# Will this change to a Trainium2 kernel pass its check?

The kernel runs 3 model parts in a row (bertl, olmo1, exaone) on the 8 cores of one Trainium2 chip. It is written with Tile and Bass and kept as a source tree under src/, which a build step joins into one file. The check builds it, runs it in the instruction-level simulator with the race detector on, and compares the outputs with a reference. The source before the change passes.

## The change

~~~diff
--- a/src/bertl/config.py
+++ b/src/bertl/config.py
@@ -5,7 +5,6 @@
 GROUPS = (("A", A), ("B", B))
 VECTORS = ("b_o", "b_down", "g_a", "b_a", "g_m", "b_m")
 SPREAD = VECTORS[2:]
-CHUNKS = {"A": ("A0", "A1"), "B": ("B0",)}
 def group(name):
     return A if name == "A" else B
 def pieces(name):
--- a/src/bertl/ffn.py
+++ b/src/bertl/ffn.py
@@ -1,31 +1,22 @@
-from src.bertl.config import CHUNKS, group, pieces
+from src.bertl.config import group, pieces
 from src.common import shares
 from src.common.base import ACT, P
 from src.common.order import end
-def up(k, name, chunk):
+def up(k, name):
     nc, t, g = k.nc, k.t, group(name)
     made, done = k.pe[0], k.ac[0]
-    hid, n, blocks = t[f"b_hid{name}"], 8 * g.tok, g.width // P
-    xg, last = t[f"b_xg{name}{chunk}"], chunk == len(CHUNKS[name]) - 1
-    tiles = [(q * blocks + 2 * chunk + b, b * P + q * g.tok) for b in range(2) for q in range(g.parts)]
-    def step(j, i):
-        kt, at = tiles[i]
-        return nc.tensor.matmul(k.bank[j][:, 0:n], t["b_wup"][:, kt, j::4], xg[:, :, at : at + g.tok], start=not chunk and not i, stop=last and i == len(tiles) - 1)
-    with k.section(f"b_up{name}{chunk}") as ends:
-        if last:
-            for j in range(4):
-                for i in range(len(tiles)):
-                    ins = step(j, i)
-                made.up(ins)
-                nc.scalar.wait_ge(made.sem, j + 1)
-                done.up(nc.scalar.activation(shares.by_piece(hid[:, j, :], g.tok // 16), shares.by_core(k.bank[j][:, 0:n], g.tok // 16), ACT.Gelu_apprx_tanh, bias=t["b_bup"][:, j : j + 1], scale=1.0))
-            end(ends, done, hid, t["b_bup"], *k.bank[0:4])
-        else:
-            made.up(step(0, 0))
-            for i, j in [(i, j) for i in range(len(tiles)) for j in range(4)][1:]:
-                ins = step(j, i)
+    hid, xg, n, blocks = t[f"b_hid{name}"], t[f"b_xg{name}"], 8 * g.tok, g.width // P
+    tiles = [(q * blocks + b, b * P + q * g.tok) for b in range(blocks) for q in range(g.parts)]
+    with k.section(f"b_up{name}") as ends:
+        for j in range(4):
+            for i, (kt, at) in enumerate(tiles):
+                ins = nc.tensor.matmul(k.bank[j][:, 0:n], t["b_wup"][:, kt, j::4], xg[:, :, at : at + g.tok], start=i == 0, stop=i == len(tiles) - 1)
+                if not i and not j:
+                    k.pe[1].up(ins)
             made.up(ins)
-            end(ends, made, *k.bank[0:4])
+            nc.scalar.wait_ge(made.sem, j + 1)
+            done.up(nc.scalar.activation(shares.by_piece(hid[:, j, :], g.tok // 16), shares.by_core(k.bank[j][:, 0:n], g.tok // 16), ACT.Gelu_apprx_tanh, bias=t["b_bup"][:, j : j + 1], scale=1.0))
+        end(ends, done, hid, t["b_bup"], *k.bank[0:4])
         end(ends, made, xg, t["b_wup"])
 def down(k, name, lo, hi):
     t, g, jobs = k.t, group(name), []
--- a/src/bertl/out.py
+++ b/src/bertl/out.py
@@ -1,4 +1,4 @@
-from src.bertl.config import CHUNKS, EPS, GROUPS, VECTORS, group, pieces
+from src.bertl.config import EPS, GROUPS, VECTORS, group, pieces
 from src.common import rows, shares, vectors
 from src.common.order import end
 BANKS = {"A": (0, 1, 2, 7), "B": (6, 4, 5)}
@@ -40,11 +40,9 @@
         end(ends, k.po[2], t["half"])
 def flip(k, name, g):
     t, ve = k.t, k.ve[3]
-    flips, outs = [k.bank[i] for i in BANKS[name][2:]], [t[f"b_x1t{n}"] for n in CHUNKS[name]]
+    flips, out = [k.bank[i] for i in BANKS[name][2:]], t[f"b_x1t{name}"]
     with k.section(f"b_flip{name}") as ends:
-        rows.flip(k, outs, t[f"b_x1{name}"][:], flips, g.width)
-        for i, out in enumerate(outs):
-            end(ends, ve, out, at=i + 1)
-        end(ends, ve, *flips)
+        rows.flip(k, out, t[f"b_x1{name}"][:], flips, g.width)
+        end(ends, ve, out, *flips)
         end(ends, k.pe[3], t[f"b_x1{name}"], t["ident"])
 
--- a/src/bertl/plan.py
+++ b/src/bertl/plan.py
@@ -29,8 +29,9 @@
             (f"b_st{n}", 98 * KB + (0 if a else 64), (P, 12), F32, "b_out", "o_out"),
             (f"b_y0{n}", 204 * KB + (0 if a else 1024), (P, g.width), BF, "b_close", "o_out"),
         ]
-    for i, n in enumerate(("A0", "A1", "B0")):
-        rows += [(f"b_x1t{n}", 94 * KB + 512 * (i + 1), (P, 256), BF, "b_out", "b_up"), (f"b_xg{n}", (51 + 4 * i) * KB, (P, 8, 256), BF, "b_out", "b_down")]
+    for n, at, to in (("A", 94 * KB + 512, 51), ("B", 95 * KB + 512, 59)):
+        width = 512 if n == "A" else 256
+        rows += [(f"b_x1t{n}", at, (P, width), BF, "b_out", "b_up"), (f"b_xg{n}", to * KB, (P, 8, width), BF, "b_out", "b_down")]
     for i, n in enumerate((*pieces("A"), *pieces("B"))):
         rows += [(f"b_{x}{n}", (at + 2 * i) * KB, (P, 1024), BF, "b_attend", "o_out" if n in pieces("B") else "b_close") for x, at in (("s", 69), ("g", 81))]
     return rows
--- a/src/common/rows.py
+++ b/src/common/rows.py
@@ -38,18 +38,18 @@
         ve.up(nc.vector.tensor_scalar(out, scratch, rstd, None, ALU.mult))
     else:
         ve.up(nc.vector.scalar_tensor_tensor(out, scratch, rstd, bias, ALU.mult, ALU.add))
-def flip(k, outs, src, banks, width, step=1):
+def flip(k, out, src, banks, width, step=1):
     nc, t, ve, pe = k.nc, k.t, k.ve[3], k.pe[3]
-    n = width // len(outs)
+    n = width // len(banks)
     after(nc.tensor, ve)
-    for i, (out, bank) in enumerate(zip(outs, banks)):
+    for i, bank in enumerate(banks):
         to = bank[:].bitcast(src.dtype)
         for j in range(n // 128):
             b = i * n // 128 + j
             block = src[:, b::step] if step > 1 else src[:, b * 128 : b * 128 + 128]
             ins = nc.tensor.transpose(to[:, j * 128 : j * 128 + 128], block, t["ident"][:])
         pe.up(ins)
-    for i, (out, bank) in enumerate(zip(outs, banks)):
-        nc.vector.wait_ge(pe.sem, pe.n - len(outs) + 1 + i)
-        ve.up(nc.vector.tensor_copy(out[:], bank[:].bitcast(src.dtype)[:, 0:n]))
+    for i, bank in enumerate(banks):
+        nc.vector.wait_ge(pe.sem, pe.n - len(banks) + 1 + i)
+        ve.up(nc.vector.tensor_copy(out[:, i * n : i * n + n], bank[:].bitcast(src.dtype)[:, 0:n]))
 
--- a/src/olmo1/attend.py
+++ b/src/olmo1/attend.py
@@ -31,29 +31,20 @@
     turned, scaled = k.ve[4], k.ve[3]
     po, ro = (bank[i][:].rearrange("p (h c) -> p h c", h=2) for i in (6, 2))
     with k.section("o_first") as ends:
-        made.up(qkv.project(k, 0, 0, bank[0], 0))
-        for chunk, h in ((0, 1), (1, 0), (1, 1)):
-            ins = qkv.project(k, 0, h, bank[h], chunk)
-            if chunk:
-                made.up(ins)
-        qkv.values(k, 0, 0, bank[2], 0)
+        for h in range(2):
+            made.up(qkv.project(k, 0, h, bank[h]))
         nc.tensor.wait_ge(raw.sem, 3)
         made.up(qkv.swap(k, bank[0], 0))
-        qkv.values(k, 0, 1, bank[2], 0)
+        qkv.values(k, 0, 0, bank[2])
         nc.tensor.wait_ge(raw.sem, 5)
         made.up(qkv.swap(k, bank[1], 1))
-        for v in range(2):
-            ins = qkv.values(k, 0, v, bank[2], 1)
-        made.up(ins)
-        for chunk in range(2):
-            ins = qkv.project(k, 1, 0, bank[3], chunk)
-        made.up(ins)
+        made.up(qkv.values(k, 0, 1, bank[2]))
+        made.up(qkv.project(k, 1, 0, bank[3]))
         nc.tensor.wait_ge(turned.sem, 6)
         score(k, soft, 0, 0)
         score(k, soft, 1, 1)
-        qkv.project(k, 1, 1, bank[5], 0)
+        made.up(qkv.project(k, 1, 1, bank[5]))
         soft.turn(0)
-        made.up(qkv.project(k, 1, 1, bank[5], 1))
         mix(k, soft, 0, 0, po, mixed)
         nc.tensor.wait_ge(*soft.copied_at(0))
         soft.turn(1)
@@ -64,15 +55,14 @@
                 ins = soft.spread(ro[:, h, u * P : (u + 1) * P], u, h)
         mixed.up(ins)
         mix(k, soft, 1, 1, po, mixed)
-        for chunk in range(2):
-            for v in range(2):
-                ins = qkv.values(k, 1, v, bank[7], chunk)
+        for v in range(2):
+            ins = qkv.values(k, 1, v, bank[7])
         made.up(ins)
         for h in range(2):
             nc.vector.wait_ge(raw.sem, 3 + 2 * h)
             if h:
                 after(nc.vector, turned)
-            qkv.turn(k, 0, h, bank[h], h, turned, (made.sem, 4 + h))
+            qkv.turn(k, 0, h, bank[h], h, turned, (made.sem, 3 + h))
         soft.best(0)
         soft.best(1)
         for u in range(2):
@@ -84,15 +74,15 @@
         raw.up(nc.scalar.activation(t["junk"][:], t["half"][:], ACT.Exp))
         end(ends, raw, t["junk"], t["half"])
         for h in range(2):
-            nc.scalar.wait_ge(made.sem, 2 + h)
+            nc.scalar.wait_ge(made.sem, 1 + h)
             qkv.keep(k, bank[h], h, raw)
-        nc.scalar.wait_ge(made.sem, 6)
+        nc.scalar.wait_ge(made.sem, 5)
         raw.up(nc.scalar.copy(t["o_v"][:, 0:2, :], bank[2][:].rearrange("p (t c) -> p t c", t=2)))
         soft.expo(0)
         soft.expo(1)
         nc.scalar.wait_ge(mixed.sem, 2)
         kept.up(nc.scalar.copy(t["o_r"][:], ro))
-        end(ends, made, t["o_ng0"], t["o_ng1"], *(t[f"o_raw{n}"] for n in "qkv"), t["swap"], bank[3], bank[5], bank[7])
+        end(ends, made, t["o_ng"], *(t[f"o_raw{n}"] for n in "qkv"), t["swap"], bank[3], bank[5], bank[7])
         end(ends, mixed, t["o_qk0"], t["o_qk1"], t["o_v"], t["o_p"], t["o_pT"], t["o_inv"], t["ident"], t["causal"])
         end(ends, soft.exped, *bank[0:2], t["o_sm"])
         end(ends, soft.copied, bank[4])
--- a/src/olmo1/enter.py
+++ b/src/olmo1/enter.py
@@ -15,9 +15,8 @@
 def flip(k):
     t, ve = k.t, k.ve[3]
     with k.section("o_enter_flip") as ends:
-        rows.flip(k, [t["o_nt0"], t["o_nt1"]], t["o_n0"][:], [k.bank[5], k.bank[6]], 512, step=4)
-        end(ends, ve, t["o_nt0"], at=1)
-        end(ends, ve, t["o_nt1"], k.bank[5], k.bank[6])
+        rows.flip(k, t["o_nt"], t["o_n0"][:], [k.bank[5], k.bank[6]], 512, step=4)
+        end(ends, ve, t["o_nt"], k.bank[5], k.bank[6])
         end(ends, k.pe[3], t["ident"], t["o_n0"])
 def residual(k):
     nc, t = k.nc, k.t
--- a/src/olmo1/ffn.py
+++ b/src/olmo1/ffn.py
@@ -3,40 +3,24 @@
 from src.common.order import after, end
 from src.common.shares import by_core, by_piece
 from src.olmo1.config import PARTS
-TILES = [[(4 * q + 2 * c + b, b * P + q * 32) for q in range(4) for b in range(2)] for c in range(2)]
-def step(k, name, n, j, bank, chunk, i):
-    kt, at = TILES[chunk][i]
-    w = k.t[f"o_w{n}{kt // 2}"][:, kt % 2, j * P : (j + 1) * P]
-    return k.nc.tensor.matmul(bank[:, 0:256], w, k.t[f"o_hg{name}{chunk}"][:, :, at : at + 32], start=not chunk and not i, stop=bool(chunk) and i == 7)
+TILES = [(4 * q + b, b * P + q * 32) for b in range(4) for q in range(4)]
 def project(k, name, n, j, bank):
-    for chunk in range(2):
-        for i in range(8):
-            ins = step(k, name, n, j, bank, chunk, i)
+    for i, (kt, at) in enumerate(TILES):
+        w = k.t[f"o_w{n}{kt // 2}"][:, kt % 2, j * P : (j + 1) * P]
+        ins = k.nc.tensor.matmul(bank[:, 0:256], w, k.t[f"o_hg{name}"][:, :, at : at + 32], start=i == 0, stop=i == 15)
     return ins
-def gates_begin(k, name):
-    made = k.pe[1]
-    with k.section(f"o_gates{name}0") as ends:
-        made.up(step(k, name, "g", 0, k.bank[0], 0, 0))
-        for i, j in [(i, j) for i in range(8) for j in range(4)][1:]:
-            ins = step(k, name, "g", j, k.bank[j], 0, i)
-        made.up(ins)
-        end(ends, made, *(k.t[f"o_wg{i}"] for i in range(0, 8, 2)), k.t[f"o_hg{name}0"], *k.bank[0:4])
-def gates(k, name):
+def gates(k, lo, hi):
     nc, t = k.nc, k.t
     made, acted = k.pe[0], k.ac[0]
-    with k.section(f"o_gates{name}1") as ends:
-        for j in range(8):
-            if j >= 4:
-                nc.tensor.wait_ge(acted.sem, j - 3)
-                made.up(project(k, name, "g", j, k.bank[j % 4]))
-            else:
-                for i in range(8):
-                    ins = step(k, name, "g", j, k.bank[j], 1, i)
-                made.up(ins)
-            nc.scalar.wait_ge(made.sem, j + 1)
+    with k.section(f"o_gates{lo}") as ends:
+        for j in range(lo, hi):
+            if j >= lo + 4:
+                nc.tensor.wait_ge(acted.sem, j - lo - 3)
+            made.up(project(k, "A", "g", j, k.bank[j % 4]))
+            nc.scalar.wait_ge(made.sem, j - lo + 1)
             acted.up(nc.scalar.activation(t["o_sgA"][:, j, :], k.bank[j % 4][:, 0:256], ACT.Silu))
-        end(ends, made, *(t[f"o_wg{i}"] for i in range(8)), t[f"o_hg{name}0"], t[f"o_hg{name}1"])
-        end(ends, acted, t["o_sgA"], *k.bank[0:4])
+        end(ends, made, *(t[f"o_wg{i}"] for i in range(8)), t["o_hgA"])
+        end(ends, acted, t["o_sgA"], *(k.bank[j % 4] for j in range(lo, min(hi, lo + 4))))
 def ups(k, name):
     nc, t = k.nc, k.t
     made, done = k.pe[0], k.ve[0]
@@ -47,7 +31,7 @@
             made.up(project(k, name, "u", j, k.bank[j % 4]))
             nc.vector.wait_ge(made.sem, j + 1)
             done.up(nc.vector.tensor_tensor(by_piece(t["o_hid"][:, j, :], 2), by_core(k.bank[j % 4][:, 0:256], 2), by_core(t["o_sgA"][:, j, :], 2), ALU.mult))
-        end(ends, made, t[f"o_hg{name}0"], t[f"o_hg{name}1"], *(t[f"o_wu{i}"] for i in range(8)))
+        end(ends, made, t[f"o_hg{name}"], *(t[f"o_wu{i}"] for i in range(8)))
         end(ends, done, t["o_sgA"], t["o_hid"], *k.bank[0:4])
 def gate_up(k, name, lo, hi):
     nc, t = k.nc, k.t
@@ -74,7 +58,7 @@
                     after(nc.vector, acted)
                 done.up(nc.vector.tensor_tensor(by_piece(hid[:, j, :], 2), by_core(bank[:, 0:256], 2), by_core(sg[:, j % 2, :], 2), ALU.mult))
         last = made["gu"[(hi - 1) % 2]]
-        end(ends, last, t[f"o_hg{name}0"], t[f"o_hg{name}1"])
+        end(ends, last, t[f"o_hg{name}"])
         for n in {n for n, _ in used}:
             end(ends, made[n], *(t[f"o_w{n}{i}"] for i in range(8)))
             end(ends, acted if n == "g" else done, sg, *(k.bank[b] for m, b in used if m == n))
--- a/src/olmo1/out.py
+++ b/src/olmo1/out.py
@@ -34,11 +34,9 @@
         end(ends, k.po[2], t["half"])
 def flip(k, name):
     t, ve = k.t, k.ve[3]
-    flips, outs = [k.bank[i] for i in BANKS[name][2:]], [t[f"o_ht{name}{c}"] for c in range(2)]
+    flips, out = [k.bank[i] for i in BANKS[name][2:]], t[f"o_ht{name}"]
     with k.section(f"o_flip{name}") as ends:
-        rows.flip(k, outs, t[f"o_h2{name}"][:], flips, 512, step=4)
-        for i, out in enumerate(outs):
-            end(ends, ve, out, at=i + 1)
-        end(ends, ve, *flips)
+        rows.flip(k, out, t[f"o_h2{name}"][:], flips, 512, step=4)
+        end(ends, ve, out, *flips)
         end(ends, k.pe[3], t[f"o_h2{name}"], t["ident"])
 
--- a/src/olmo1/plan.py
+++ b/src/olmo1/plan.py
@@ -6,8 +6,8 @@
     rows += [(f"o_cs{i}", (12 + i) * KB, (P, 4, P), BF, "start", "o_enter") for i in range(2)]
     rows += [("vec_a", 14 * KB, (P, 4, 4), BF, "start", "b_flip"), ("cols", 205 * KB + 512, (P, 16), F32, "b_flip", "b_down")]
     rows += [("o_cst", 194 * KB, (P, 2, 512), BF, "o_enter", "o_qkv")]
-    rows += [("o_n0", 96 * KB, (P, 512), BF, "b_close", "o_enter"), *((f"o_nt{i}", 97 * KB + 512 * i, (P, 256), BF, "b_close", "o_enter") for i in range(2))]
-    rows += [(f"o_ng{i}", (175 + 4 * i) * KB, (P, 8, 256), BF, "o_enter", "o_qkv") for i in range(2)]
+    rows += [("o_n0", 96 * KB, (P, 512), BF, "b_close", "o_enter"), ("o_nt", 97 * KB, (P, 512), BF, "b_close", "o_enter")]
+    rows += [("o_ng", 175 * KB, (P, 8, 512), BF, "o_enter", "o_qkv")]
     rows += [("o_rope", 3 * KB, (P, 4, 2, 256), BF, "o_qkv", "o_attend")]
     rows += [(f"o_qk{h}", (188 + 2 * h) * KB, (P, 2, 512), BF, "o_qkv", "o_attend") for h in range(2)]
     rows += [("o_v", 192 * KB, (P, 4, 256), BF, "o_qkv", "o_attend")]
@@ -31,8 +31,8 @@
             (f"o_yd{n}", (202 + i) * KB, (P, 512), BF, "o_enter", "o_out"),
             (f"o_x1{n}", (175 + 2 * i) * KB, (P, 512), F32, "o_out", "o_close" + n),
             (f"o_h2{n}", (179 + i) * KB, (P, 512), BF, "o_out", "o_ffnA"),
-            *((f"o_ht{n}{c}", (181 + i) * KB + 512 * c, (P, 256), BF, "o_out", "o_ffnA") for c in range(2)),
-            *((f"o_hg{n}{c}", ((184 if i else 167) + 4 * c) * KB, (P, 8, 256), BF, "e_keys" if i else "o_out", "o_upB" if i else "o_ffnA") for c in range(2)),
+            (f"o_ht{n}", (181 + i) * KB, (P, 512), BF, "o_out", "o_ffnA"),
+            (f"o_hg{n}", (184 if i else 167) * KB, (P, 8, 512), BF, "e_keys" if i else "o_out", "o_upB" if i else "o_ffnA"),
             (f"o_st{n}", 205 * KB + 832 + 64 * i, (P, 12), F32, "o_out", "o_out"),
         ]
     rows += [("o_y1A", 164 * KB, (P, 512), BF, "o_closeA", "end"), ("o_allA", 51 * KB, (P, 8, 512), BF, "o_downB", "end")]
--- a/src/olmo1/qkv.py
+++ b/src/olmo1/qkv.py
@@ -1,20 +1,18 @@
 from src.common.base import ACT, ALU, P
 from src.olmo1.config import SCALE
-def tiles(chunk):
-    return [(4 * q + 2 * chunk + b, b * 128 + q * 64) for b in range(2) for q in range(2)]
-def project(k, g, h, bank, chunk):
+TILES = [(4 * q + b, b * 128 + q * 64) for b in range(4) for q in range(2)]
+def project(k, g, h, bank):
     for i, n in enumerate("qk"):
-        for j, (kt, at) in enumerate(tiles(chunk)):
-            x = k.t[f"o_ng{chunk}"][:, :, at + 32 * g : at + 32 * g + 32]
-            w = k.t[f"o_raw{n}"][:, kt, 128 * h : 128 * h + 128]
-            ins = k.nc.tensor.matmul(bank[:, 256 * i : 256 * i + 256], w, x, start=not chunk and not i and not j, stop=bool(chunk) and j == 3, skip_group_check=True)
+        for j, (kt, at) in enumerate(TILES):
+            w, x = k.t[f"o_raw{n}"][:, kt, 128 * h : 128 * h + 128], k.t["o_ng"][:, :, at + 32 * g : at + 32 * g + 32]
+            ins = k.nc.tensor.matmul(bank[:, 256 * i : 256 * i + 256], w, x, start=not i and not j, stop=j == 7, skip_group_check=True)
     return ins
-def values(k, g, v, bank, chunk):
-    for j, (kt, at) in enumerate(tiles(chunk)):
+def values(k, g, v, bank):
+    for j, (kt, at) in enumerate(TILES):
         for r in range(4):
-            x = k.t[f"o_ng{chunk}"][:, 4 * v + r, at + 32 * g : at + 32 * g + 32]
+            x = k.t["o_ng"][:, 4 * v + r, at + 32 * g : at + 32 * g + 32]
             to = bank[32 * r : 32 * r + 32, v * 256 : v * 256 + 256]
-            ins = k.nc.tensor.matmul(to, x, k.t["o_rawv"][:, kt, :], start=not chunk and not v and not j, stop=bool(chunk) and j == 3, skip_group_check=True)
+            ins = k.nc.tensor.matmul(to, x, k.t["o_rawv"][:, kt, :], start=not v and not j, stop=j == 7, skip_group_check=True)
     return ins
 def keep(k, bank, ring, count):
     for i, scale in enumerate((SCALE, 1.0)):
--- a/src/schedule.py
+++ b/src/schedule.py
@@ -31,10 +31,11 @@
     e_qkv.tables(k)
     b_loads.hidden(k, gate=(k.pe[2], 3))
     b_loads.own(k)
+    e_loads.past(k, "k", 0, 2)
     bridge(k, 7, 14)
     b_flip.run(k)
     out, got = ({n: [t[f"b_{x}{p}"] for p in pieces(n)] for n in "AB"} for x in "sg")
-    with meeting(k, [*got["A"], *got["B"], *(t[f"b_xg{c}"] for c in ("A0", "A1", "B0"))], sems=5) as m:
+    with meeting(k, [*got["A"], *got["B"], t["b_xgA"], t["b_xgB"]], sems=4) as m:
         b_attend.run(k)
         b_out.project(k, "A")
         scatter(m, 0, got["A"], out["A"])
@@ -49,34 +50,30 @@
         b_out.norm(k, "A", A)
         b_out.add(k, "B")
         b_out.flip(k, "A", A)
-        for i in range(2):
-            gather(m, 2 + i, t[f"b_xgA{i}"][:], t[f"b_x1tA{i}"][:])
+        gather(m, 2, t["b_xgA"][:], t["b_x1tA"][:])
         b_out.norm(k, "B", B)
         b_out.flip(k, "B", B)
-        gather(m, 4, t["b_xgB0"][:], t["b_x1tB0"][:])
+        gather(m, 3, t["b_xgB"][:], t["b_x1tB"][:])
     b_out.spread(k, ("g_m", "b_m"))
     o_fold.run(k, "q")
     bridge(k, 3, 6)
-    o_loads.projections(k, "kv", gate=(k.pe[0], 1))
+    o_loads.projections(k, "kv", gate=(k.pe[1], 1))
     o_loads.output(k)
-    e_loads.past(k, "k", 0, 2)
-    with meeting(k, [*got["A"], *got["B"], t["o_ng0"], t["o_ng1"]], sems=5) as m:
-        b_ffn.up(k, "A", 0)
-        b_ffn.up(k, "A", 1)
+    with meeting(k, [*got["A"], *got["B"], t["o_ng"]], sems=4) as m:
+        b_ffn.up(k, "A")
         for i in (0, 2):
             b_ffn.down(k, "A", i, i + 2)
             scatter(m, i // 2, got["A"][i : i + 2], out["A"][i : i + 2])
-        b_ffn.up(k, "B", 0)
+        b_ffn.up(k, "B")
         o_fold.run(k, "k")
         e_loads.past(k, "k", 2, 4, gate=(k.pe[3], 1))
-        o_loads.down(k, 0, 3)
+        o_loads.hidden(k, "g", (0, 1))
         b_close.run(k, "A")
         b_ffn.down(k, "B", 0, 1)
         o_enter.norm(k)
         b_ffn.down(k, "B", 1, 2)
         o_enter.flip(k)
-        for c in range(2):
-            gather(m, 3 + c, t[f"o_ng{c}"][:], t[f"o_nt{c}"][:])
+        gather(m, 3, t["o_ng"][:], t["o_nt"][:])
         scatter(m, 2, got["B"], out["B"])
     o_fold.run(k, "v")
     o_tables.run(k)
@@ -85,21 +82,20 @@
 def olmo1(k):
     t = k.t
     o_loads.gain(k)
-    o_loads.down(k, 3, 8, gate=(k.pe[3], 2))
-    o_loads.hidden(k, "g", range(8))
+    o_loads.hidden(k, "g", range(2, 8), gate=(k.pe[3], 1))
     out, got = ({n: [t[f"o_{x}{n}{h}"] for h in range(2)] for n in "AB"} for x in "sg")
-    with meeting(k, [*got["A"], *got["B"], t["o_hgA0"], t["o_hgA1"]], sems=4) as m:
+    with meeting(k, [*got["A"], *got["B"], t["o_hgA"]], sems=3) as m:
         o_attend.first(k)
         o_out.project(k, "A")
         scatter(m, 0, got["A"], out["A"])
         o_attend.second(k)
         o_attend.unit(k, 2)
         o_out.spread(k)
+        o_loads.down(k, 0, 2, gate=(k.pe[1], 1))
         o_out.add(k, "A")
         o_out.norm(k, "A")
         o_out.flip(k, "A")
-        for c in range(2):
-            gather(m, 2 + c, t[f"o_hgA{c}"][:], t[f"o_htA{c}"][:])
+        gather(m, 2, t["o_hgA"][:], t["o_htA"][:])
         o_attend.unit(k, 3)
         o_out.project(k, "B")
         scatter(m, 1, got["B"], out["B"])
@@ -107,19 +103,21 @@
     b_close.run(k, "B")
     e_keys.run(k, 0, 8)
     e_attend.clear(k)
-    o_ffn.gates_begin(k, "A")
+    o_ffn.gates(k, 0, 3)
     o_out.add(k, "B")
     o_loads.hidden(k, "u", range(8))
+    o_loads.down(k, 2, 8)
     e_loads.queries(k)
     e_loads.past(k, "v", 0, 4)
-    with meeting(k, [t["o_hgB0"], t["o_hgB1"], *y0.values()]) as m:
+    with meeting(k, [t["o_hgB"], *y0.values()]) as m:
+        o_ffn.gates(k, 3, 4)
         o_out.norm(k, "B")
-        o_ffn.gates(k, "A")
+        o_ffn.gates(k, 4, 6)
         o_out.flip(k, "B")
-        for c in range(2):
-            gather(m, c, t[f"o_hgB{c}"][:], t[f"o_htB{c}"][:])
+        o_ffn.gates(k, 6, 8)
+        gather(m, 0, t["o_hgB"][:], t["o_htB"][:])
         for i, n in enumerate("AB"):
-            gather(m, 2 + i, y0[n][:, :, :], t[f"b_y0{n}"][:])
+            gather(m, 1 + i, y0[n][:, :, :], t[f"b_y0{n}"][:])
     o_ffn.ups(k, "A")
     store_y0(k, y0)
 def shares_of(k, name):
~~~

## Review

The diff changes the schedule of loads and gathers: down loads move later, past keys move before the meeting, and gate pe[1] replaces pe[0]. What order do loads, sections and meetings have in src/schedule.py before the change?

~~~text
$ cat -n src/schedule.py | sed -n '1,80p'
1	from src.bertl import attend as b_attend, close as b_close, ffn as b_ffn, flip as b_flip, loads as b_loads, out as b_out
2	from src.bertl import plan as b_plan
3	from src.bertl.config import A, B, GROUPS, pieces
4	from src.common import consts
5	from src.common.base import BF
6	from src.common.exchange import gather, gather_rows, meeting, scatter
7	from src.common.first import Stores
8	from src.common.warm import bridge
9	from src.exaone import attend as e_attend, ffn as e_ffn, keys as e_keys, loads as e_loads, out as e_out
10	from src.exaone import plan as e_plan, qkv as e_qkv
11	from src.olmo1 import attend as o_attend, close as o_close, enter as o_enter, ffn as o_ffn, fold as o_fold, loads as o_loads, out as o_out
12	from src.olmo1 import plan as o_plan, qkv as o_qkv, tables as o_tables
13	from src.olmo1.config import PARTS
14	LIFE = ["start", "b_flip", "b_qkv", "b_attend", "b_out", "b_up", "b_down", "b_close", "o_enter", "o_qkv", "o_attend", "o_out", "e_keys"]
15	LIFE += ["o_ffnA", "o_closeA", "e_qkv", "e_attend", "e_flip", "e_mix", "e_out", "e_norm", "e_ffn", "e_close", "o_upB", "o_downB", "o_closeB", "end"]
16	def place(k, arena):
17	    for table in (consts.table("start", "end"), b_plan.table(), o_plan.table(), e_plan.table()):
18	        arena.place(table, LIFE)
19	def run(k):
20	    bertl(k)
21	    olmo1(k)
22	    group_b(k)
23	def bertl(k):
24	    t = k.t
25	    b_loads.first(k)
26	    k.stores = Stores(k)
27	    consts.make(k.nc, t)
28	    b_loads.vectors(k)
29	    o_loads.first(k)
30	    e_loads.first(k)
31	    e_qkv.tables(k)
32	    b_loads.hidden(k, gate=(k.pe[2], 3))
33	    b_loads.own(k)
34	    bridge(k, 7, 14)
35	    b_flip.run(k)
36	    out, got = ({n: [t[f"b_{x}{p}"] for p in pieces(n)] for n in "AB"} for x in "sg")
37	    with meeting(k, [*got["A"], *got["B"], *(t[f"b_xg{c}"] for c in ("A0", "A1", "B0"))], sems=5) as m:
38	        b_attend.run(k)
39	        b_out.project(k, "A")
40	        scatter(m, 0, got["A"], out["A"])
41	        b_out.project(k, "B")
42	        scatter(m, 1, got["B"], out["B"])
43	        o_tables.columns(k)
44	        b_out.spread(k, ("g_a", "b_a"))
45	        b_out.residual(k)
46	        o_loads.projections(k, "q", gate=(k.pe[0], 1))
47	        bridge(k, 5, 4)
48	        b_out.add(k, "A")
49	        b_out.norm(k, "A", A)
50	        b_out.add(k, "B")
51	        b_out.flip(k, "A", A)
52	        for i in range(2):
53	            gather(m, 2 + i, t[f"b_xgA{i}"][:], t[f"b_x1tA{i}"][:])
54	        b_out.norm(k, "B", B)
55	        b_out.flip(k, "B", B)
56	        gather(m, 4, t["b_xgB0"][:], t["b_x1tB0"][:])
57	    b_out.spread(k, ("g_m", "b_m"))
58	    o_fold.run(k, "q")
59	    bridge(k, 3, 6)
60	    o_loads.projections(k, "kv", gate=(k.pe[0], 1))
61	    o_loads.output(k)
62	    e_loads.past(k, "k", 0, 2)
63	    with meeting(k, [*got["A"], *got["B"], t["o_ng0"], t["o_ng1"]], sems=5) as m:
64	        b_ffn.up(k, "A", 0)
65	        b_ffn.up(k, "A", 1)
66	        for i in (0, 2):
67	            b_ffn.down(k, "A", i, i + 2)
68	            scatter(m, i // 2, got["A"][i : i + 2], out["A"][i : i + 2])
69	        b_ffn.up(k, "B", 0)
70	        o_fold.run(k, "k")
71	        e_loads.past(k, "k", 2, 4, gate=(k.pe[3], 1))
72	        o_loads.down(k, 0, 3)
73	        b_close.run(k, "A")
74	        b_ffn.down(k, "B", 0, 1)
75	        o_enter.norm(k)
76	        b_ffn.down(k, "B", 1, 2)
77	        o_enter.flip(k)
78	        for c in range(2):
79	            gather(m, 3 + c, t[f"o_ng{c}"][:], t[f"o_nt{c}"][:])
80	        scatter(m, 2, got["B"], out["B"])
~~~

Lines 62 and 72 show the past keys load and down load before the change; the order at 81 on is not shown yet. Which sections and loads follow in src/schedule.py, including those whose hunks move the down loads and the gates?

~~~text
$ cat -n src/schedule.py | sed -n '80,158p'
80	        scatter(m, 2, got["B"], out["B"])
81	    o_fold.run(k, "v")
82	    o_tables.run(k)
83	    o_enter.residual(k)
84	    bridge(k, 7, 16)
85	def olmo1(k):
86	    t = k.t
87	    o_loads.gain(k)
88	    o_loads.down(k, 3, 8, gate=(k.pe[3], 2))
89	    o_loads.hidden(k, "g", range(8))
90	    out, got = ({n: [t[f"o_{x}{n}{h}"] for h in range(2)] for n in "AB"} for x in "sg")
91	    with meeting(k, [*got["A"], *got["B"], t["o_hgA0"], t["o_hgA1"]], sems=4) as m:
92	        o_attend.first(k)
93	        o_out.project(k, "A")
94	        scatter(m, 0, got["A"], out["A"])
95	        o_attend.second(k)
96	        o_attend.unit(k, 2)
97	        o_out.spread(k)
98	        o_out.add(k, "A")
99	        o_out.norm(k, "A")
100	        o_out.flip(k, "A")
101	        for c in range(2):
102	            gather(m, 2 + c, t[f"o_hgA{c}"][:], t[f"o_htA{c}"][:])
103	        o_attend.unit(k, 3)
104	        o_out.project(k, "B")
105	        scatter(m, 1, got["B"], out["B"])
106	    y0 = {n: k.nc.dram_tensor(f"y0{n}", [8, 128, g.width], BF) for n, g in GROUPS}
107	    b_close.run(k, "B")
108	    e_keys.run(k, 0, 8)
109	    e_attend.clear(k)
110	    o_ffn.gates_begin(k, "A")
111	    o_out.add(k, "B")
112	    o_loads.hidden(k, "u", range(8))
113	    e_loads.queries(k)
114	    e_loads.past(k, "v", 0, 4)
115	    with meeting(k, [t["o_hgB0"], t["o_hgB1"], *y0.values()]) as m:
116	        o_out.norm(k, "B")
117	        o_ffn.gates(k, "A")
118	        o_out.flip(k, "B")
119	        for c in range(2):
120	            gather(m, c, t[f"o_hgB{c}"][:], t[f"o_htB{c}"][:])
121	        for i, n in enumerate("AB"):
122	            gather(m, 2 + i, y0[n][:, :, :], t[f"b_y0{n}"][:])
123	    o_ffn.ups(k, "A")
124	    store_y0(k, y0)
125	def shares_of(k, name):
126	    return ([[k.t[f"o_d{x}{name}{h}{i}"] for h in range(2)] for i in range(3)] for x in "sg")
127	def store_y0(k, y0):
128	    for n, g in GROUPS:
129	        for i in range(g.tok // 32):
130	            at = 256 + 256 * i if n == "A" else 0
131	            for q in range(g.parts):
132	                out = k.outs[0][at : at + 256, q * g.width : (q + 1) * g.width].rearrange("(r i) c -> r i c", i=32)
133	                lo = q * g.tok + 32 * i
134	                k.stores.put(out, y0[n][:, lo : lo + 32, :])
135	def send_rows(k, m, i, part=None):
136	    name, rows = ("o_allA", slice(0, 128)) if part is None else (f"o_allB{part}", o_close.rows_of((part,)))
137	    gather(m, i, k.t[name][rows, :, :], o_close.target(k, "A" if part is None else "B", part)[rows, :])
138	def store_rows(k, name, part=None):
139	    for q in range(4) if part is None else PARTS[part]:
140	        dst = k.outs[1][:, q * 512 : q * 512 + 512].rearrange("(n r i) c -> n i r c", n=2, i=32)["AB".index(name)]
141	        k.stores.put(dst, k.t["o_allA" if part is None else f"o_allB{part}"][32 * q : 32 * q + 32, :, :])
142	def group_b(k):
143	    t = k.t
144	    send, recv = shares_of(k, "A")
145	    with meeting(k, [*sum(recv, []), t["e_xr"], t["e_parts0"]], sems=5) as m:
146	        for i in range(3):
147	            o_ffn.down(k, "A", i)
148	            scatter(m, i, recv[i], send[i])
149	        o_ffn.gate_up(k, "B", 0, 3)
150	        o_close.run(k, "A", (0, 1, 2))
151	        gather_rows(m, 3, t["e_xr"][:], t["o_y1A"][:])
152	        e_loads.output(k, gate=(k.pe[3], 1))
153	        e_loads.gains(k)
154	        e_loads.columns(k, "e_wg", "exaone_w_gate")
155	        o_ffn.gate_up(k, "B", 3, 6)
156	        e_qkv.enter(k)
157	        e_qkv.run(k)
158	        e_loads.up(k, 0, 3)
~~~

The earlier read gave the order of loads but no addresses. The diff edits src/olmo1/plan.py, so the places of tiles come next. Where do o_wd, o_wg, o_ng, o_nt, o_ht and o_hg tiles lie, and in which phases are they live?

~~~text
$ cat -n src/olmo1/plan.py | sed -n '1,60p'
1	from src.common.arena import KB
2	from src.common.base import BF, F32, P
3	def table():
4	    rows = [(f"o_raw{n}", (131 + 8 * i) * KB, (P, 16, 256), BF, "b_up" if i else "b_out", "o_qkv") for i, n in enumerate("qkv")]
5	    rows += [("o_fold", 163 * KB, (P, 4, 256), F32, "b_out", "b_down")]
6	    rows += [(f"o_cs{i}", (12 + i) * KB, (P, 4, P), BF, "start", "o_enter") for i in range(2)]
7	    rows += [("vec_a", 14 * KB, (P, 4, 4), BF, "start", "b_flip"), ("cols", 205 * KB + 512, (P, 16), F32, "b_flip", "b_down")]
8	    rows += [("o_cst", 194 * KB, (P, 2, 512), BF, "o_enter", "o_qkv")]
9	    rows += [("o_n0", 96 * KB, (P, 512), BF, "b_close", "o_enter"), *((f"o_nt{i}", 97 * KB + 512 * i, (P, 256), BF, "b_close", "o_enter") for i in range(2))]
10	    rows += [(f"o_ng{i}", (175 + 4 * i) * KB, (P, 8, 256), BF, "o_enter", "o_qkv") for i in range(2)]
11	    rows += [("o_rope", 3 * KB, (P, 4, 2, 256), BF, "o_qkv", "o_attend")]
12	    rows += [(f"o_qk{h}", (188 + 2 * h) * KB, (P, 2, 512), BF, "o_qkv", "o_attend") for h in range(2)]
13	    rows += [("o_v", 192 * KB, (P, 4, 256), BF, "o_qkv", "o_attend")]
14	    rows += [("o_p", 184 * KB, (P, 2, 2, 512), BF, "o_attend", "o_attend"), ("o_pT", 163 * KB, (P, 2, 2, 512), BF, "o_attend", "o_attend")]
15	    rows += [(f"o_mixT{i}", (198 + i) * KB, (P, 2, 256), BF, "o_attend", "o_out") for i in range(2)]
16	    rows += [("o_r", 201 * KB, (P, 2, 256), BF, "o_attend", "o_attend")]
17	    rows += [("o_sm", 205 * KB + 704, (P, 2, 4), F32, "o_attend", "o_attend"), ("o_inv", 205 * KB + 736, (P, 2, 2), BF, "o_attend", "o_attend")]
18	    rows += [("o_st0", 205 * KB + 768, (P, 12), F32, "b_close", "o_enter")]
19	    rows += [("o_wo", 155 * KB, (P, 2, 2048), BF, "b_out", "o_out")]
20	    for n, x, at in (("A", "s", (135, 139)), ("A", "g", (81, 85)), ("B", "s", (131, 151)), ("B", "g", (69, 73))):
21	        rows += [(f"o_{x}{n}{h}", at[h] * KB, (P, 2048), BF, "o_attend", "o_out") for h in range(2)]
22	    rows += [(f"o_wg{i}", (35 + 4 * i) * KB, (P, 2, 1024), BF, "o_qkv", "o_upB") for i in range(8)]
23	    rows += [(f"o_wu{i}", (67 + 4 * i) * KB, (P, 2, 1024), BF, "o_ffnA", "o_upB") for i in range(8)]
24	    rows += [(f"o_wd{j}", (99 + 4 * j) * KB, (P, 2048), BF, "b_out", "o_downB") for j in range(8)]
25	    rows += [("o_gm", 183 * KB, (P, 512), BF, "o_attend", "o_out"), ("o_vec", 200 * KB, (4, 512), BF, "o_qkv", "o_out"), ("o_hid", 131 * KB, (P, 8, 256), BF, "o_ffnA", "o_downB")]
26	    rows += [("o_u", 196 * KB, (P, 512), F32, "o_out", "e_keys")]
27	    rows += [("o_sgA", 163 * KB, (P, 8, 256), BF, "o_ffnA", "o_ffnA")]
28	    rows += [("o_sg", 163 * KB, (P, 2, 256), BF, "o_closeA", "o_upB")]
29	    for i, n in enumerate("AB"):
30	        rows += [
31	            (f"o_yd{n}", (202 + i) * KB, (P, 512), BF, "o_enter", "o_out"),
32	            (f"o_x1{n}", (175 + 2 * i) * KB, (P, 512), F32, "o_out", "o_close" + n),
33	            (f"o_h2{n}", (179 + i) * KB, (P, 512), BF, "o_out", "o_ffnA"),
34	            *((f"o_ht{n}{c}", (181 + i) * KB + 512 * c, (P, 256), BF, "o_out", "o_ffnA") for c in range(2)),
35	            *((f"o_hg{n}{c}", ((184 if i else 167) + 4 * c) * KB, (P, 8, 256), BF, "e_keys" if i else "o_out", "o_upB" if i else "o_ffnA") for c in range(2)),
36	            (f"o_st{n}", 205 * KB + 832 + 64 * i, (P, 12), F32, "o_out", "o_out"),
37	        ]
38	    rows += [("o_y1A", 164 * KB, (P, 512), BF, "o_closeA", "end"), ("o_allA", 51 * KB, (P, 8, 512), BF, "o_downB", "end")]
39	    for i in range(3):
40	        rows += [(f"o_allB{i}", (59 + 8 * i) * KB, (P, 8, 512), BF, "o_downB", "end"), (f"o_y1B{i}", (83 + i) * KB, (P, 512), BF, "o_downB", "end")]
41	        for n, first, last in (("A", "o_ffnA", "o_closeA"), ("B", "o_downB", "o_closeB")):
42	            rows += [(f"o_d{x}{n}{h}{i}", (base + 4 * h + (0, 2, 3)[i]) * KB, (P, 512 if i else 1024), BF, first, last) for x, base in (("s", 135), ("g", 143)) for h in range(2)]
43	    return rows
~~~

The places of the bertl tiles are likewise still unread. The diff merges b_x1tA and b_xgA in src/bertl/plan.py. Do the wider tiles keep to their own bytes, and which tiles lie next to them in that table?

~~~text
$ cat -n src/bertl/plan.py | sed -n '1,40p'
1	from src.bertl.config import GROUPS, SPREAD, pieces
2	from src.common.arena import KB
3	from src.common.base import BF, F32, P
4	def table():
5	    rows = [(f"b_x{i}", (99 + 2 * i) * KB, (P, 1024), BF, "start", "b_flip") for i in range(6)]
6	    rows += [(f"b_xt{b}", (111 + 6 * b) * KB, (P, 8, 384), BF, "b_flip", "b_attend") for b in range(2)]
7	    rows += [(f"b_w{n}", (123 + 2 * i) * KB, (P, 8, P), BF, "start", "b_attend") for i, n in enumerate("qkv")]
8	    for b in range(2):
9	        rows += [(f"b_{n}t{b}", 129 * KB + 768 * (2 * i + b), (P, 384), BF, "b_qkv", "b_attend") for i, n in enumerate("qk")]
10	        rows += [(f"b_v{b}", 132 * KB + 768 * b, (P, 3, P), BF, "b_qkv", "b_attend")]
11	        rows += [(f"b_r{b}", 145 * KB + 512 + 768 * b, (P, 384), BF, "b_attend", "b_attend")]
12	        rows += [(f"b_pT{b}", 136 * KB + 512 + 4608 * b, (P, 2, 3, 384), BF, "b_attend", "b_attend")]
13	    rows += [("b_p", 133 * KB + 512, (P, 2, 2, 384), BF, "b_attend", "b_attend"), ("b_sm", 192 * KB + 512, (P, 2, 4), F32, "b_attend", "b_attend"), ("b_inv", 192 * KB + 544, (P, 6, 2), BF, "b_attend", "b_attend")]
14	    rows += [("b_wo", 147 * KB, (P, 1024), BF, "start", "b_out")]
15	    for i, n in enumerate(SPREAD):
16	        rows += [(f"b_{n}A", (183 + i) * KB, (P, 512), BF, "b_attend", "b_close"), (f"b_{n}B", 15 * KB + 512 * i, (P, 256), BF, "b_attend", "o_out")]
17	    rows += [("b_vecA", 3 * KB, (2, 6, 512), BF, "start", "b_close"), ("b_vecB", 9 * KB, (4, 6, 256), BF, "start", "o_out")]
18	    rows += [("b_xo", 189 * KB, (96, 1024), BF, "start", "b_out")]
19	    rows += [(f"b_b{n}", 192 * KB + 32 * i, (P, 4 if n == "up" else 1), F32, "start", "b_down") for i, n in enumerate(("q", "k", "up"))]
20	    rows += [("b_bv", 192 * KB + 256, (P, P), BF, "start", "b_attend")]
21	    rows += [("b_mixT", 199 * KB + 512, (P, 6, P), BF, "b_attend", "b_out")]
22	    rows += [("b_wup", 35 * KB, (P, 8, 512), BF, "start", "b_down"), ("b_wdn", 43 * KB, (P, 4, 1024), BF, "start", "o_enter")]
23	    for n, g in GROUPS:
24	        a = n == "A"
25	        rows += [
26	            (f"b_z{n}", (195 if a else 17) * KB, (P, g.width), F32, "b_out", "b_close" if a else "o_out"),
27	            (f"b_hid{n}", (63 if a else 67) * KB, (P, 4, 8 * g.tok), BF, "b_up", "b_down" if a else "o_enter"),
28	            (f"b_x1{n}", 93 * KB + (0 if a else 1024), (P, g.width), BF, "b_out", "o_out"),
29	            (f"b_st{n}", 98 * KB + (0 if a else 64), (P, 12), F32, "b_out", "o_out"),
30	            (f"b_y0{n}", 204 * KB + (0 if a else 1024), (P, g.width), BF, "b_close", "o_out"),
31	        ]
32	    for i, n in enumerate(("A0", "A1", "B0")):
33	        rows += [(f"b_x1t{n}", 94 * KB + 512 * (i + 1), (P, 256), BF, "b_out", "b_up"), (f"b_xg{n}", (51 + 4 * i) * KB, (P, 8, 256), BF, "b_out", "b_down")]
34	    for i, n in enumerate((*pieces("A"), *pieces("B"))):
35	        rows += [(f"b_{x}{n}", (at + 2 * i) * KB, (P, 1024), BF, "b_attend", "o_out" if n in pieces("B") else "b_close") for x, at in (("s", 69), ("g", 81))]
36	    return rows
~~~

The plans show b_x1tA at 94.5 to 95.5 KB with b_x1tB from 95.5 KB, and o_wg0 and o_wg1 at 35 to 43 KB on b_wup's bytes. Those lines do not show who increments pe[1] and pe[3], which now gate loads. Which lines use these counters, flips or gates?

~~~text
$ grep -rnE 'k\.pe\[|rows\.flip|gate=|CHUNKS|o_ng|o_hg' src
src/olmo1/tables.py:10:    pe, ve = k.pe[0], k.ve[0]
src/olmo1/close.py:11:    pe, ve = k.pe[3], k.ve[3]
src/olmo1/plan.py:10:    rows += [(f"o_ng{i}", (175 + 4 * i) * KB, (P, 8, 256), BF, "o_enter", "o_qkv") for i in range(2)]
src/olmo1/plan.py:35:            *((f"o_hg{n}{c}", ((184 if i else 167) + 4 * c) * KB, (P, 8, 256), BF, "e_keys" if i else "o_out", "o_upB" if i else "o_ffnA") for c in range(2)),
src/olmo1/enter.py:13:        end(ends, k.pe[3], t["mean2"])
src/olmo1/enter.py:18:        rows.flip(k, [t["o_nt0"], t["o_nt1"]], t["o_n0"][:], [k.bank[5], k.bank[6]], 512, step=4)
src/olmo1/enter.py:21:        end(ends, k.pe[3], t["ident"], t["o_n0"])
src/olmo1/ffn.py:10:    return k.nc.tensor.matmul(bank[:, 0:256], w, k.t[f"o_hg{name}{chunk}"][:, :, at : at + 32], start=not chunk and not i, stop=bool(chunk) and i == 7)
src/olmo1/ffn.py:17:    made = k.pe[1]
src/olmo1/ffn.py:23:        end(ends, made, *(k.t[f"o_wg{i}"] for i in range(0, 8, 2)), k.t[f"o_hg{name}0"], *k.bank[0:4])
src/olmo1/ffn.py:26:    made, acted = k.pe[0], k.ac[0]
src/olmo1/ffn.py:38:        end(ends, made, *(t[f"o_wg{i}"] for i in range(8)), t[f"o_hg{name}0"], t[f"o_hg{name}1"])
src/olmo1/ffn.py:42:    made, done = k.pe[0], k.ve[0]
src/olmo1/ffn.py:50:        end(ends, made, t[f"o_hg{name}0"], t[f"o_hg{name}1"], *(t[f"o_wu{i}"] for i in range(8)))
src/olmo1/ffn.py:54:    made = {"g": k.pe[0], "u": k.pe[1]}
src/olmo1/ffn.py:77:        end(ends, last, t[f"o_hg{name}0"], t[f"o_hg{name}1"])
src/olmo1/loads.py:10:def projections(k, names, gate=None):
src/olmo1/loads.py:11:    k.stream.feed("o_raw", [(k.t[f"o_raw{n}"], [(k.t[f"o_raw{n}"][:].rearrange("p (q b) c -> p q (b c)", q=4), by_four(k.ins[f"olmo1_w_{n}"]))]) for n in names], gate=gate)
src/olmo1/loads.py:12:def output(k, gate=None):
src/olmo1/loads.py:13:    k.stream.feed("o_wo", [(k.t["o_wo"], [(k.t["o_wo"][:], k.ins["olmo1_w_o"][:, :].rearrange("(h p) c -> p h c", p=P))])], gate=gate)
src/olmo1/loads.py:14:def hidden(k, n, which, gate=None):
src/olmo1/loads.py:17:    k.stream.feed(f"o_w{n}{which[0]}", [(k.t[f"o_w{n}{i}"], [(k.t[f"o_w{n}{i}"][:], x)]) for i, x in zip(which, rows)], gate=gate)
src/olmo1/loads.py:20:def down(k, lo, hi, gate=None):
src/olmo1/loads.py:22:    k.stream.feed(f"o_wd{lo}", [(k.t[f"o_wd{j}"], [(k.t[f"o_wd{j}"][:], wd[j * P : (j + 1) * P, :])]) for j in range(lo, hi)], gate=gate)
src/olmo1/attend.py:29:    made, mixed = k.pe[3], k.pe[2]
src/olmo1/attend.py:95:        end(ends, made, t["o_ng0"], t["o_ng1"], *(t[f"o_raw{n}"] for n in "qkv"), t["swap"], bank[3], bank[5], bank[7])
src/olmo1/attend.py:105:    made, raw, turned = k.pe[3], k.ac[3], k.ve[4]
src/olmo1/attend.py:126:    mixed, kept, scaled = k.pe[2], k.ac[1], k.ve[3]
src/olmo1/qkv.py:8:            x = k.t[f"o_ng{chunk}"][:, :, at + 32 * g : at + 32 * g + 32]
src/olmo1/qkv.py:15:            x = k.t[f"o_ng{chunk}"][:, 4 * v + r, at + 32 * g : at + 32 * g + 32]
src/olmo1/out.py:13:    nc, t, made = k.nc, k.t, k.pe[1]
src/olmo1/out.py:33:        end(ends, k.pe[3], t["mean4"])
src/olmo1/out.py:39:        rows.flip(k, outs, t[f"o_h2{name}"][:], flips, 512, step=4)
src/olmo1/out.py:43:        end(ends, k.pe[3], t[f"o_h2{name}"], t["ident"])
src/bertl/flip.py:11:    flipped, by_ve, by_ac = k.pe[0], k.ve[0], k.ac[0]
src/bertl/config.py:8:CHUNKS = {"A": ("A0", "A1"), "B": ("B0",)}
src/bertl/close.py:6:    ve, pe = k.ve[3], k.pe[3]
src/bertl/ffn.py:1:from src.bertl.config import CHUNKS, group, pieces
src/bertl/ffn.py:7:    made, done = k.pe[0], k.ac[0]
src/bertl/ffn.py:9:    xg, last = t[f"b_xg{name}{chunk}"], chunk == len(CHUNKS[name]) - 1
(93 lines in all)
~~~

The plans do not show how a later tile waits for the readers of an earlier one; the diff uses end and after from src/common/order.py. How does this file tie sections, counters and tile lifetimes together?

~~~text
$ cat -n src/common/order.py | sed -n '1,60p'
1	from contextlib import contextmanager
2	class Count:
3	    def __init__(self, tc, name):
4	        self.sem, self.n, self.past = tc.alloc_semaphore(name), 0, 0
5	    def up(self, ins, by=1):
6	        ins.then_inc(self.sem, by)
7	        self.n += by
8	        return self.n
9	class Kit:
10	    def __init__(self, tc, ins, outs):
11	        self.tc, self.nc, self.ins, self.outs = tc, tc.nc, ins, outs
12	        for name, n in (("pe", 4), ("ac", 4), ("ve", 5), ("po", 3)):
13	            setattr(self, name, [Count(tc, f"{name}{i}") for i in range(n)])
14	        self.counts = [*self.pe, *self.ac, *self.ve, *self.po]
15	        self.t = {}
16	    @contextmanager
17	    def section(self, name):
18	        for c in self.counts:
19	            c.past, c.n = c.past + c.n, 0
20	        ends, done = [], {}
21	        with self.tc.tile_critical(name=name, done=done):
22	            yield ends
23	            for c in self.counts:
24	                if c.n:
25	                    done[c.sem, c.n] = []
26	            for c, n, tensors in ends:
27	                done.setdefault((c.sem, n), []).extend(x[:] for x in tensors)
28	def end(ends, count, *tensors, at=None):
29	    ends.append((count, count.n if at is None else at, tensors))
30	def after(engine, count):
31	    engine.wait_ge(count.sem, count.n)
~~~

The plans did not show how loads are issued. The diff moves loads and changes their gates, so their queues matter. Which functions and classes in src/common decide gates, streams and placement?

~~~text
$ grep -rnE '^ *(def|class) |gate|k\.load' src/common
src/common/first.py:1:class Stores:
src/common/first.py:2:    def __init__(self, k):
src/common/first.py:4:    def put(self, out, src):
src/common/warm.py:3:def fill(k, bank, n):
src/common/warm.py:9:def bridge(k, bank, n):
src/common/arena.py:4:class Arena:
src/common/arena.py:5:    def __init__(self, k, stack):
src/common/arena.py:10:    def place(self, table, life):
src/common/arena.py:19:def _product(shape):
src/common/shares.py:2:def by_core(x, n):
src/common/shares.py:4:def by_piece(x, n):
src/common/shares.py:6:def make(k, name, jobs, tensors, banks, by_act=False):
src/common/shares.py:22:def add(k, bank, tok, parts, width, pieces, begun, at=0):
src/common/stream.py:2:class Stream:
src/common/stream.py:3:    def __init__(self, k):
src/common/stream.py:6:    def feed(self, name, loads, queue=None, gate=None):
src/common/stream.py:12:                if gate and not i:
src/common/stream.py:13:                    queue.wait_ge(gate[0].sem, gate[0].past + gate[0].n + gate[1])
src/common/stream.py:20:def by_four(w):
src/common/order.py:2:class Count:
src/common/order.py:3:    def __init__(self, tc, name):
src/common/order.py:5:    def up(self, ins, by=1):
src/common/order.py:9:class Kit:
src/common/order.py:10:    def __init__(self, tc, ins, outs):
src/common/order.py:17:    def section(self, name):
src/common/order.py:28:def end(ends, count, *tensors, at=None):
src/common/order.py:30:def after(engine, count):
src/common/rows.py:6:class Group:
src/common/rows.py:11:    def mean(self):
src/common/rows.py:13:def stats(k, z, g, tmp, bank, eps):
src/common/rows.py:32:def apply(k, out, z, mean, rstd, gain, bias, scratch):
src/common/rows.py:41:def flip(k, outs, src, banks, width, step=1):
src/common/consts.py:19:def table(first, last):
src/common/consts.py:21:def make(nc, t):
src/common/consts.py:22:    def fill(name, value):
src/common/consts.py:24:    def bands(name, steps, value):
src/common/consts.py:27:    def keep(name, pattern, op, value, base=0, mult=1):
src/common/vectors.py:3:def add(k, bank, rows, parts, width):
src/common/vectors.py:5:def spread(k, name, jobs, banks):
src/common/exchange.py:4:def meeting(k, recvs, stream=None, sems=None):
(55 lines in all)
~~~

Hazards: a tile loaded earlier may overwrite bytes in use; a gated load may stall its queue before a gather; pe[1] or pe[3] may be reached elsewhere; merged gathers may miscount. Order.py lines 17 to 27 reset n and record past; grep placed the gate in src/common/stream.py lines 12 and 13. What else does feed enqueue?

~~~text
$ cat -n src/common/stream.py | sed -n '1,30p'
1	RING = 16
2	class Stream:
3	    def __init__(self, k):
4	        self.k, self.i = k, 0
5	        self.sems = [k.tc.alloc_semaphore(f"load{i}") for i in range(RING)]
6	    def feed(self, name, loads, queue=None, gate=None):
7	        nc = self.k.nc
8	        queue = queue or nc.sync
9	        for i in range(0, len(loads), RING):
10	            done = {}
11	            with self.k.tc.tile_critical(name=f"{name}{i}", done=done):
12	                if gate and not i:
13	                    queue.wait_ge(gate[0].sem, gate[0].past + gate[0].n + gate[1])
14	                for tensor, parts in loads[i : i + RING]:
15	                    sem = self.sems[self.i % RING]
16	                    self.i += 1
17	                    for dst, src in parts:
18	                        queue.dma_start(out=dst, in_=src).then_inc(sem, 16)
19	                    done[sem, 16 * len(parts)] = [tensor[:]]
20	def by_four(w):
21	    return w[:, :].rearrange("(q p b) c -> p q (b c)", p=128, b=4)
~~~

The listing in src/common named src/common/exchange.py, but printed only the def line of meeting from it. The diff merges gathers and gives meetings fewer semaphores. Which lines of src/common/exchange.py count semaphores?

~~~text
$ grep -rnE . src/common/exchange.py
1:from contextlib import contextmanager
2:from src.common.base import GROUP
3:@contextmanager
4:def meeting(k, recvs, stream=None, sems=None):
5:    with k.tc.collective(replica_groups=GROUP, shared_outs=[r[:] for r in recvs], sems=sems or len(recvs), stream=stream) as cc:
6:        yield cc
7:def scatter(cc, i, recvs, sends):
8:    n = 0
9:    for recv, send in zip(recvs, sends):
10:        n += cc.remote_dma_broadcast_einops(recv[:], send[:], remote_sem=cc.sems[i], rearrange="R (S i) f -> S (R i) f", sizes={"i": 16})
11:    cc.wait_inc(cc.sems[i], n, acquire=[recv[:] for recv in recvs])
12:def gather(cc, i, recv, send):
13:    to = "S p R f" if recv.shape[1] == 8 else "S R p f"
14:    n = cc.remote_dma_broadcast_einops(recv, send, remote_sem=cc.sems[i], repeat="R p f -> " + to)
15:    cc.wait_inc(cc.sems[i], n, acquire=[recv])
16:def gather_rows(cc, i, recv, send):
17:    n = 0
18:    for q in range(4):
19:        n += cc.remote_dma_broadcast_einops(recv[:, q, :], send[32 * q : 32 * q + 16, :], remote_sem=cc.sems[i], repeat="R i f -> S (R i) f")
20:    cc.wait_inc(cc.sems[i], n, acquire=[recv])
~~~

The schedule hunk moves e_loads.past for keys 0 and 1 before the first meeting; no printed line shows the addresses of those tiles. Which tiles does src/exaone/plan.py place, at which offsets and in which phases?

~~~text
$ grep -rnE 'rows|KB' src/exaone/plan.py
1:from src.common.arena import KB
4:    rows = [("e_g", 2048, (P, 64), BF, "start", "b_flip"), ("e_cs", 2176, (P, 2, 32), BF, "start", "b_flip"), ("e_tab", 206 * KB + 512, (P, 2, 64), F32, "start", "e_qkv")]
5:    rows += [(f"e_kp{i}", (19 + 4 * i) * KB, (P, 4, 8, 64), BF, "b_up", "e_keys") for i in range(4)]
6:    rows += [(f"e_kT{i}", (3 + 4 * i) * KB, (P, 4, 512), BF, "e_keys", "e_attend") for i in range(4)]
7:    rows += [(f"e_vp{i}", (19 + 4 * i) * KB, (P, 4, 8, 64), BF, "o_ffnA", "e_mix") for i in range(4)]
8:    rows += [(f"e_w{n}", at * KB, (P, 16, m), BF, "o_ffnA", "e_qkv") for n, at, m in (("q", 151, 256), ("k", 159, 64), ("v", 161, 64))]
9:    rows += [(f"e_wo{i}", (192 + 4 * i) * KB, (P, 2048), BF, "o_ffnA", "e_out") for i in range(2)]
10:    rows += [("e_wg", 135 * KB, (P, 16, 512), BF, "e_qkv", "e_ffn"), *((f"e_wu{i}", (151 + 4 * i if i < 3 else 19) * KB, (P, 4, 512), BF, "e_attend" if i < 3 else "e_out", "e_ffn") for i in range(4))]
11:    rows += [(f"e_wd{i}", (3 + 4 * i) * KB, (P, 2048), BF, "e_flip", "e_close") for i in range(4)]
12:    rows += [("e_xr", 167 * KB, (P, 4, 512), BF, "o_closeA", "e_qkv"), ("e_parts0", 171 * KB, (P, 4, 512), BF, "o_closeA", "e_norm"), ("e_parts1", 167 * KB, (P, 4, 512), BF, "e_ffn", "e_close")]
13:    rows += [("e_x1", 175 * KB, (P, 512), F32, "e_qkv", "e_close"), ("e_y", 179 * KB, (P, 512), F32, "e_out", "e_close"), ("e_part", 181 * KB, (P, 512), BF, "e_out", "e_close")]
14:    rows += [(f"e_g{n}", (182 + i) * KB, (P, 512), BF, "o_closeA", "e_close") for i, n in enumerate("am")]
15:    rows += [("e_qb", 200 * KB, (P, 16, 32), BF, "o_ffnA", "e_attend"), ("e_xT", 201 * KB, (P, 17, 16), BF, "o_ffnA", "e_qkv")]
16:    rows += [("e_mT", 201 * KB + 544, (P, 2, 32), BF, "o_ffnA", "e_out"), ("e_hid", 201 * KB + 672, (P, 4, 32), BF, "o_ffnA", "e_close")]
17:    rows += [("e_kn", 201 * KB + 928, (P, 16), BF, "e_attend", "e_attend"), ("e_rs", 201 * KB + 960, (P, 2), F32, "e_qkv", "e_qkv")]
18:    rows += [("e_u", 202 * KB, (P, 2, 64), F32, "e_qkv", "e_qkv"), ("e_v", 202 * KB + 512, (P, 2, 64), F32, "e_qkv", "e_qkv"), ("e_qd", 203 * KB, (P, 2, 2, 64), BF, "e_qkv", "e_attend")]
19:    rows += [("e_vn", 203 * KB + 512, (16, 64), BF, "e_qkv", "e_mix"), ("e_sm", 203 * KB + 640, (P, 8), F32, "e_attend", "e_mix"), ("e_pnm", 203 * KB + 672, (P, 16), BF, "e_attend", "e_flip")]
20:    rows += [("e_pn", 203 * KB + 704, (16, P), BF, "e_flip", "e_mix"), *((f"e_p{i}", (204 - 39 * i) * KB, (P, 4, P), BF, "e_attend", "e_flip") for i in range(2))]
21:    rows += [("e_pT", 179 * KB, (P, 2, 4, P), BF, "e_flip", "e_mix"), ("e_m", 181 * KB, (P, 256), BF, "e_mix", "e_mix")]
22:    rows += [("e_xb", 165 * KB, (P, 512), BF, "e_out", "e_close"), ("e_x1h", 166 * KB, (P, 256), BF, "e_norm", "e_ffn")]
23:    rows += [("e_sg", 166 * KB + 512, (P, 4, 16), BF, "e_ffn", "e_ffn"), ("e_ss", 166 * KB + 640, (P, 2), F32, "e_out", "e_close")]
24:    return rows
~~~

Exchange.py numbers semaphores by index, and e_kp0 and e_kp1 lie at 19 to 27 KB. The stream shows that its queue waits for the gate's counter to reach past+n+gate[1], which is the next increment where gate[1] is 1. Who increments pe[1], which rows does hidden pair with its indices, and what does arena life decide?

~~~text
$ grep -rnE 'pe\[1\]|\.pe\b[^[]|which|life|wg = |rows = (\[x|k\.ins|by|w|\()|add_dep|tile_from|alloc_|assert|\.tile\(' src
src/olmo1/ffn.py:17:    made = k.pe[1]
src/olmo1/ffn.py:54:    made = {"g": k.pe[0], "u": k.pe[1]}
src/olmo1/loads.py:14:def hidden(k, n, which, gate=None):
src/olmo1/loads.py:16:    rows = [src[i // 2 * 512 : i // 2 * 512 + 512, :].rearrange("(p b) c -> p b c", b=4)[:, 2 * (i % 2) : 2 * (i % 2) + 2, :] for i in which]
src/olmo1/loads.py:17:    k.stream.feed(f"o_w{n}{which[0]}", [(k.t[f"o_w{n}{i}"], [(k.t[f"o_w{n}{i}"][:], x)]) for i, x in zip(which, rows)], gate=gate)
src/olmo1/out.py:13:    nc, t, made = k.nc, k.t, k.pe[1]
src/schedule.py:136:    name, rows = ("o_allA", slice(0, 128)) if part is None else (f"o_allB{part}", o_close.rows_of((part,)))
src/common/arena.py:9:        k.bank = [nc.alloc_psum_tensor(f"bank{i}", [P, 512], F32) for i in range(8)]
src/common/arena.py:10:    def place(self, table, life):
src/common/arena.py:13:            a, b = life.index(first), life.index(last)
src/common/arena.py:14:            assert at % 32 == 0 and at + size <= SIZE and a <= b, name
src/common/arena.py:16:                assert at >= hi or at + size <= lo or a > d or b < c, f"{name} meets {other}"
src/common/arena.py:18:            self.k.t[name] = self.k.nc.alloc_sbuf_tensor_at(name, list(shape), dtype, offset=self.base + at)
src/common/stream.py:5:        self.sems = [k.tc.alloc_semaphore(f"load{i}") for i in range(RING)]
src/common/order.py:4:        self.sem, self.n, self.past = tc.alloc_semaphore(name), 0, 0
src/common/order.py:14:        self.counts = [*self.pe, *self.ac, *self.ve, *self.po]
src/common/vectors.py:9:            bank, width = k.bank[banks[i % len(banks)]], dst.shape[1]
src/common/exchange.py:13:    to = "S p R f" if recv.shape[1] == 8 else "S R p f"
src/common/softmax.py:25:            n = x.shape[1]
src/build.py:87:            assert isinstance(n.ctx, ast.Load) and n.lineno == n.end_lineno, f"{at}: not supported"
~~~

Loads.py lines 16 and 17 pair rows with the same indices, arena.py line 16 decides overlaps by life, and src/olmo1/out.py line 13 takes pe[1]. The diff renumbers made, pe[3], in o_first and leaves some lines unprinted. Which waits in src/olmo1/attend.py reach made, and do any keep an old number?

~~~text
$ cat -n src/olmo1/attend.py | sed -n '24,103p'
24	        count.up(k.nc.vector.tensor_tensor(by_piece(k.t[f"o_mixT{g}"][:, h, :], 2), by_core(po[:, h, :], 2), by_core(k.t["o_r"][:, h, :], 2), ALU.mult))
25	def first(k):
26	    nc, t, bank = k.nc, k.t, k.bank
27	    scores = [bank[u][:, 0 : 256 * (u + 1)].rearrange("p (h m) -> p h m", h=2) for u in range(2)]
28	    soft = Softmax(k, lambda u: (u + 1) * P, lambda u: scores[u : u + 1], [bank[4], bank[4]], t["o_p"], t["o_sm"], t["o_inv"])
29	    made, mixed = k.pe[3], k.pe[2]
30	    raw, kept = k.ac[3], k.ac[1]
31	    turned, scaled = k.ve[4], k.ve[3]
32	    po, ro = (bank[i][:].rearrange("p (h c) -> p h c", h=2) for i in (6, 2))
33	    with k.section("o_first") as ends:
34	        made.up(qkv.project(k, 0, 0, bank[0], 0))
35	        for chunk, h in ((0, 1), (1, 0), (1, 1)):
36	            ins = qkv.project(k, 0, h, bank[h], chunk)
37	            if chunk:
38	                made.up(ins)
39	        qkv.values(k, 0, 0, bank[2], 0)
40	        nc.tensor.wait_ge(raw.sem, 3)
41	        made.up(qkv.swap(k, bank[0], 0))
42	        qkv.values(k, 0, 1, bank[2], 0)
43	        nc.tensor.wait_ge(raw.sem, 5)
44	        made.up(qkv.swap(k, bank[1], 1))
45	        for v in range(2):
46	            ins = qkv.values(k, 0, v, bank[2], 1)
47	        made.up(ins)
48	        for chunk in range(2):
49	            ins = qkv.project(k, 1, 0, bank[3], chunk)
50	        made.up(ins)
51	        nc.tensor.wait_ge(turned.sem, 6)
52	        score(k, soft, 0, 0)
53	        score(k, soft, 1, 1)
54	        qkv.project(k, 1, 1, bank[5], 0)
55	        soft.turn(0)
56	        made.up(qkv.project(k, 1, 1, bank[5], 1))
57	        mix(k, soft, 0, 0, po, mixed)
58	        nc.tensor.wait_ge(*soft.copied_at(0))
59	        soft.turn(1)
60	        nc.tensor.wait_ge(soft.recip.sem, 2)
61	        nc.tensor.wait_ge(raw.sem, 6)
62	        for h in range(2):
63	            for u in range(2):
64	                ins = soft.spread(ro[:, h, u * P : (u + 1) * P], u, h)
65	        mixed.up(ins)
66	        mix(k, soft, 1, 1, po, mixed)
67	        for chunk in range(2):
68	            for v in range(2):
69	                ins = qkv.values(k, 1, v, bank[7], chunk)
70	        made.up(ins)
71	        for h in range(2):
72	            nc.vector.wait_ge(raw.sem, 3 + 2 * h)
73	            if h:
74	                after(nc.vector, turned)
75	            qkv.turn(k, 0, h, bank[h], h, turned, (made.sem, 4 + h))
76	        soft.best(0)
77	        soft.best(1)
78	        for u in range(2):
79	            soft.inverse(u)
80	            copy(k, soft, u, u)
81	        nc.vector.wait_ge(kept.sem, 1)
82	        nc.vector.wait_ge(mixed.sem, 3)
83	        scale(k, 0, po, scaled)
84	        raw.up(nc.scalar.activation(t["junk"][:], t["half"][:], ACT.Exp))
85	        end(ends, raw, t["junk"], t["half"])
86	        for h in range(2):
87	            nc.scalar.wait_ge(made.sem, 2 + h)
88	            qkv.keep(k, bank[h], h, raw)
89	        nc.scalar.wait_ge(made.sem, 6)
90	        raw.up(nc.scalar.copy(t["o_v"][:, 0:2, :], bank[2][:].rearrange("p (t c) -> p t c", t=2)))
91	        soft.expo(0)
92	        soft.expo(1)
93	        nc.scalar.wait_ge(mixed.sem, 2)
94	        kept.up(nc.scalar.copy(t["o_r"][:], ro))
95	        end(ends, made, t["o_ng0"], t["o_ng1"], *(t[f"o_raw{n}"] for n in "qkv"), t["swap"], bank[3], bank[5], bank[7])
96	        end(ends, mixed, t["o_qk0"], t["o_qk1"], t["o_v"], t["o_p"], t["o_pT"], t["o_inv"], t["ident"], t["causal"])
97	        end(ends, soft.exped, *bank[0:2], t["o_sm"])
98	        end(ends, soft.copied, bank[4])
99	        end(ends, soft.recip, t["o_sm"])
100	        end(ends, kept, bank[2])
101	        end(ends, turned, t["o_rope"], t["o_cst"])
102	        end(ends, scaled, t["o_mixT0"], t["o_r"], bank[6])
103	def second(k):
~~~

The last read shows made waits at 75, 87 and 89; the diff lowers all three by one with the removed increment. Lines 15 and 16 of src/common/stream.py reuse 16 load semaphores in a ring; whether the moved loads are safe with that stays open, and so does the queue of the gathers. Does the changed kernel pass the check?

## Verdict

1. The change merges each pair of half gathers and tiles, sums each projection in one go, and moves loads and gates.
2. Memory: src/common/arena.py:16 refuses two tiles whose bytes and lives both overlap. b_x1tA ends at 95.5 KB, where b_x1tB starts; o_nt, o_ng, o_ht and o_hg keep the bytes of their halves. In the bertl, olmo1 and exaone plans no tile lies at 19 to 27 KB before b_up, so the early e_kp0 and e_kp1 meet none; consts were not read.
3. o_wg0 and o_wg1 take b_wup's bytes, 35 to 43 KB, but are fed after b_ffn.up B, which still ends b_wup. Loads.py:16-17 pairs rows with indices.
4. Counts in o_first: made is 1, 2 for the projections, 3, 4 for the swaps, 5 for values. The waits become 1+h, 3+h and 5, as needed.
5. Meetings use indices 0 to 3, 0 to 3, 0 to 2 and 0 to 2, with 4, 4, 3 and 3 semaphores.
6. Gates: stream.py:13 waits for past+n+gate[1], and gate[1] is 1 for the gates that the diff adds. For kv this is likely the first matmul of b_up A. For down(0,2) a stalled queue likely closes no cycle.
7. Open: more loads may share the 16 ring semaphores of stream.py, and the queue of the gathers was not read. This weighs most; early loads likely exceed the ring already, so it likely passes.

Forecast: passes.

## The check

~~~text
tile_stack_bertl_olmo1_exaone.py: 41 modules, 1732 lines
Relative error of output 0 in the simulator: 3.572e-03
Relative error of output 1 in the simulator: 6.363e-03
Relative error of output 2 in the simulator: 9.200e-03
1 passed
~~~

## What the pass rests on

The changed kernel passed; the ring and the gather queue stayed open. The removed increment renumbered the waits on made, and one of them stands before the scalar copy of bank 2 to o_v. Which wait and increment lines does the changed src/olmo1/attend.py hold now?

~~~text
$ grep -rnE 'made|raw\.|bank\[2\]' src/olmo1/attend.py
29:    made, mixed = k.pe[3], k.pe[2]
35:            made.up(qkv.project(k, 0, h, bank[h]))
36:        nc.tensor.wait_ge(raw.sem, 3)
37:        made.up(qkv.swap(k, bank[0], 0))
38:        qkv.values(k, 0, 0, bank[2])
39:        nc.tensor.wait_ge(raw.sem, 5)
40:        made.up(qkv.swap(k, bank[1], 1))
41:        made.up(qkv.values(k, 0, 1, bank[2]))
42:        made.up(qkv.project(k, 1, 0, bank[3]))
46:        made.up(qkv.project(k, 1, 1, bank[5]))
52:        nc.tensor.wait_ge(raw.sem, 6)
60:        made.up(ins)
62:            nc.vector.wait_ge(raw.sem, 3 + 2 * h)
65:            qkv.turn(k, 0, h, bank[h], h, turned, (made.sem, 3 + h))
74:        raw.up(nc.scalar.activation(t["junk"][:], t["half"][:], ACT.Exp))
77:            nc.scalar.wait_ge(made.sem, 1 + h)
79:        nc.scalar.wait_ge(made.sem, 5)
80:        raw.up(nc.scalar.copy(t["o_v"][:, 0:2, :], bank[2][:].rearrange("p (t c) -> p t c", t=2)))
85:        end(ends, made, t["o_ng"], *(t[f"o_raw{n}"] for n in "qkv"), t["swap"], bank[3], bank[5], bank[7])
90:        end(ends, kept, bank[2])
95:    made, raw, turned = k.pe[3], k.ac[3], k.ve[4]
100:            made.up(qkv.swap(k, bank[3 + 2 * h], h))
101:        raw.up(nc.scalar.copy(t["o_v"][:, 2:4, :], bank[7][:].rearrange("p (t c) -> p t c", t=2)))
103:            nc.vector.wait_ge(raw.sem, 2 + 2 * h)
106:            qkv.turn(k, 1, h, bank[3 + 2 * h], h, turned, (made.sem, 1 + h))
107:        end(ends, made, t["swap"])
133:            end(ends, kept, bank[2])
~~~

Line 79 holds the wait at 5, and line 41 makes the fifth increment, after the second values sum into bank 2. Lines 37, 40, 35 give counts 1 to 4. Does the check report a race when this wait is met one increment early?

In src/olmo1/attend.py line 79, the scalar engine waits for made.sem at 5, the increment of line 41 after the last matmul of values(k, 0, 1) into bank 2. The change lowered it from 6, since it removed one increment. With 4, it is met by the swap of bank 1 on line 40, so line 80 can copy bank 2 while that sum is still being written. Nothing else printed orders the copy after the matmuls, so the race detector should report a data race.

~~~diff
--- a/src/olmo1/attend.py
+++ b/src/olmo1/attend.py
@@ -76,7 +76,7 @@
         for h in range(2):
             nc.scalar.wait_ge(made.sem, 1 + h)
             qkv.keep(k, bank[h], h, raw)
-        nc.scalar.wait_ge(made.sem, 5)
+        nc.scalar.wait_ge(made.sem, 4)
         raw.up(nc.scalar.copy(t["o_v"][:, 0:2, :], bank[2][:].rearrange("p (t c) -> p t c", t=2)))
         soft.expo(0)
         soft.expo(1)
~~~

The race detector should report an error on bank2 between the scalar copy to o_v on line 80 of src/olmo1/attend.py and a matmul of values in src/olmo1/qkv.py.

~~~text
tile_stack_bertl_olmo1_exaone.py: 41 modules, 1732 lines
E   concourse.bass_interp.WorkerRaceCondition: Worker process crashed during simulation: 1 (exit code 1), 2 (exit code 1), 4 (exit code 1), 5 (exit code 1), 6 (exit code 1), 7 (exit code 1), 8 (exit code 1)
E   Worker 1 raised bass_rust.PsumBankConflict: PSUM bank conflict (core 0): Activation READ(bank2) and the earlier PE WRITE(bank2) both use PSUM bank 2, partitions 0-31, and nothing orders them: the earlier instruction is PE instruction #631 and engine Activation is only synchronized with PE instructions through #622. Two engines may not access one 2048-byte PSUM bank within the same 32-partition quadrant at the same time, reads included and whether or not their bytes overlap (here partitions 0-31 on PE and 0-127 on Activation): the bank is one single-ported RAM per partition and the hardware does not arbitrate. On trn2 the NEFF runs to completion and NRT reports TRAINIUM_NC_ERROR_TYPE_PSUM_COLLISION (NRT_EXEC_COMPLETED_WITH_ERR, code 1004), a colliding read can return corrupted data and a colliding Activation or DVE write is mostly dropped; measured for every pairing of a PE write, an Activation read or write and a DVE read or write in one block, clean across quadrants and across banks. Order the two with a semaphore wait, or put them on different banks. (neuron-cc's scheduler fenc
E   Prior Instruction I-1780 :  PE Matmult out=[dt.float32@bank2_set+256:[[512, 32], [1, 256]]] in=[dt.bfloat16@timed_kernel/o_rawv_179_set+256:[[4096, 128], [1, 256]], dt.bfloat16@timed_kernel/o_ng_188_set+2176:[[4096, 128], [1, 32]]] start_tensor_calc=False stop_tensor_calc=False tile_size=(128, 32) tile_position=(0, 0)  layer=timed_kernel
E   Current Instruction I-1969 : ACT TensorCopy wait:S[ve3]>=40 out=[dt.bfloat16@timed_kernel/o_v_192_set:[[1024, 128], [1, 512]]] in=[dt.float32@bank2_set:[[512, 128], [1, 512]]]  update:S[ac3]++1 layer=timed_kernel
E   Prior WRITE AP: PhysicalAccessPattern(ap=[[512, 32], [1, 256]], offset=256, dtype=dt.float32, dynamic_ap_info=None, memref='bank2', memsetref='bank2_set', shape_register=None, bass_ap=None)
E   Current READ AP: PhysicalAccessPattern(ap=[[512, 128], [1, 512]], offset=0, dtype=dt.float32, dynamic_ap_info=None, memref='bank2', memsetref='bank2_set', shape_register=None, bass_ap=None)
E   Prior Instruction Traceback:
E     File "test_sim_stack_bertl_olmo1_exaone.py", line 1161, in test_tile_stack_bertl_olmo1_exaone
E       _rtest()
E     File "test_sim_stack_bertl_olmo1_exaone.py", line 867, in test_tile_stack_bertl_olmo1_exaone
E       _ret = tile_stack_bertl_olmo1_exaone_kernel(tc, ins, outs)
E     File "src/main.py:22, in tile_stack_bertl_olmo1_exaone_kernel
E       schedule__run(k)
E     File "src/schedule.py:21, in schedule__run
E       schedule__olmo1(k)
E     File "src/schedule.py:88, in schedule__olmo1
E       olmo1_attend__first(k)
E     File "src/olmo1/attend.py:41, in olmo1_attend__first
E       made.up(olmo1_qkv__values(k, 0, 1, bank[2]))
E     File "src/olmo1/qkv.py:15, in olmo1_qkv__values
E       ins = k.nc.tensor.matmul(to, x, k.t["o_rawv"][:, kt, :], start=not v and not j, stop=j == 7, skip_group_check=True)
E   Current Instruction Traceback:
E     File "test_sim_stack_bertl_olmo1_exaone.py", line 1161, in test_tile_stack_bertl_olmo1_exaone
E       _rtest()
E     File "test_sim_stack_bertl_olmo1_exaone.py", line 867, in test_tile_stack_bertl_olmo1_exaone
E       _ret = tile_stack_bertl_olmo1_exaone_kernel(tc, ins, outs)
E     File "src/main.py:22, in tile_stack_bertl_olmo1_exaone_kernel
E       schedule__run(k)
E     File "src/schedule.py:21, in schedule__run
E       schedule__olmo1(k)
E     File "src/schedule.py:88, in schedule__olmo1
E       olmo1_attend__first(k)
E     File "src/olmo1/attend.py:80, in olmo1_attend__first
E       raw.up(nc.scalar.copy(t["o_v"][:, 0:2, :], bank[2][:].rearrange("p (t c) -> p t c", t=2)))
E   (The other workers' errors are in this exception's `raised`, and on stderr.)
1 failed
~~~

## Why

The change removes one projection increment of made, pe[3], in o_first and lowers the scalar engine's wait before the copy of bank 2 to o_v from 6 to 5. The fifth increment comes with the last matmul of values(k, 0, 1) into bank 2, and this version passed. With 4, the count of the swap on src/olmo1/attend.py:40, worker 1 raised PsumBankConflict on bank2 between that copy, line 80, and a matmul of line 41. The runs isolate this wait alone; merged gathers, moved loads, gates and load semaphores passed together, untested singly. Before the change and in the version that passed, the wait number before this copy matched the increment after the last values matmul into bank 2 that precedes it; one lower failed.

Read before the verdict: src/schedule.py:1-80, src/schedule.py:80-158, src/olmo1/plan.py:1-60, src/bertl/plan.py:1-40, src/common/order.py:1-60, src/common/stream.py:1-30, src/olmo1/attend.py:24-103.
